# Will this change to a Trainium2 kernel pass its check?

The kernel runs 3 model parts in a row (unet, mamba780, pythia1b) on the 8 cores of one Trainium2 chip. It is written with Tile and Bass and kept as a source tree under src/, which a build step joins into one file. The check builds it, runs it in the instruction-level simulator with the race detector on, and compares the outputs with a reference. The source before the change passes.

## The change

~~~diff
--- a/src/pythia/ffn.py
+++ b/src/pythia/ffn.py
@@ -5,9 +5,9 @@
 def up(k, bank, blocks):
     s, pe = k.sb, k.pe
     pe.wait_ge(k.sem("pn.m"), 4)
-    for load in (L_UP0, L_UP1):
+    for j in blocks:
+        load = L_UP0 if j < UP // 2 else L_UP1
         pe.wait_ge(ring(k, load), TURN * (load // RING + 1))
-    for j in blocks:
         for ch in range(CHUNKS):
             mm = pe.matmul(bank[:, TOK * j : TOK * j + TOK], s["wup"][:, ch, 128 * j : 128 * j + 128], s["hm"][:, ch], start=(ch == 0), stop=(ch == 15))
     if UP - 1 in blocks:
--- a/src/pythia/plan.py
+++ b/src/pythia/plan.py
@@ -29,8 +29,8 @@
     past = k.ins["pythia1b_v_past"].rearrange("b o s e -> s (b o) e")
     return [_thirds(k.sb[f"pw{x}"], _rows(k.ins[f"pythia1b_w_{x}"]), (0, 6, 11, 16)) for x in "kqv"] + [_thirds(k.sb["vp"], past, (0, 8, 16, 24))]
 def up(k, half):
-    cuts = (0, 3, 6, 8) if half == 0 else (8, 11, 14, 16)
-    return [_thirds(k.sb["wup"], _rows(k.ins["pythia1b_w_up"]), cuts)]
+    cols = slice(512 * half, 512 * half + 512)
+    return [_thirds(k.sb["wup"][:, :, cols], _rows(k.ins["pythia1b_w_up"])[:, :, cols], (0, 6, 11, 16))]
 def last(k):
     o, dn = _rows(k.ins["pythia1b_w_o"]), _rows(k.ins["pythia1b_w_down"])
     w = k.sb["pwo"]
--- a/src/schedule.py
+++ b/src/schedule.py
@@ -52,7 +52,6 @@
     stream.issue(k, mamba.L_O, mamba.output_loads(k))
     stream.issue(k, pythia.L_K, pythia.attention(k))
     stream.issue(k, pythia.L_UP0, pythia.up(k, 0))
-    stream.issue(k, pythia.L_UP1, pythia.up(k, 1))
 def mamba_layer(k, y0):
     b = k.ps
     k.pe.wait_ge(k.sem("pk.ac"), 6)
@@ -123,6 +122,7 @@
     load_table(k, SQRT)
     k.sp.wait_ge(k.sem("mo.xp"), 1)
     k.sp.wait_ge(k.sem("mg.r24"), 64)
+    stream.issue(k, pythia.L_UP1, pythia.up(k, 1))
     stream.issue(k, pythia.L_PO, pythia.last(k))
     m_output.sum24(k, b[6], b[7])
     rows.partial_pe(k, 0, b[3])
~~~

## Review

The diff moves the issue of pythia.L_UP1 in src/schedule.py from the early group of stream.issue calls to a place after the waits on mo.xp and mg.r24. This read of src/schedule.py is to show what stands before and after the old place: which engine work and which other loads lie there?

~~~text
$ cat -n src/schedule.py | sed -n '36,115p'
36	    mamba.dt_loads(k)
37	    prep.columns(k, k.ps[7])
38	    prep.diagonals(k)
39	    warm(k, 18, k.ps[5])
40	    attention.run(k, p_prep.dmas)
41	    conv.send(k, 3, "gB", 256)
42	    prep.gains(k)
43	    prep.repeats(k)
44	    k.pe.wait_ge(k.sem("un.h"), 8)
45	    warm(k, 14, k.ps[5])
46	    output.project(k)
47	    p_prep.columns(k, k.ps[5])
48	    p_prep.keys(k, (k.ps[0], k.ps[1]), k.ps[7])
49	def mamba_stream(k, y0):
50	    after_gather(k, 4)
51	    output.own_rows(k, y0)
52	    stream.issue(k, mamba.L_O, mamba.output_loads(k))
53	    stream.issue(k, pythia.L_K, pythia.attention(k))
54	    stream.issue(k, pythia.L_UP0, pythia.up(k, 0))
55	    stream.issue(k, pythia.L_UP1, pythia.up(k, 1))
56	def mamba_layer(k, y0):
57	    b = k.ps
58	    k.pe.wait_ge(k.sem("pk.ac"), 6)
59	    output.turn_rows(k)
60	    norm.squares(k)
61	    proj.first(k, (b[3], b[1], b[2]))
62	    proj.dt(k, b[0])
63	    norm.sums(k, b[7])
64	    proj.channels(k, b[4], 512)
65	    decay.steps(k, b[0])
66	    proj.channels(k, b[5], 640)
67	    decay.cumulate(k, b[0])
68	    decay.fades(k, 0, b[7])
69	    norm.spread(k, b[6])
70	    m_conv.pad(k)
71	    decay.fades(k, 1, b[0])
72	    for x in (2, 0, 1, 3, 4):
73	        m_conv.scale(k, x)
74	    decay.fades(k, 2, b[7])
75	    m_conv.taps(k, 0)
76	    decay.fades(k, 3, b[0])
77	    m_conv.taps(k, 1)
78	    decay.fades(k, 4, b[7])
79	    proj.gate(k, b[6], 2, "mn.dv", 2)
80	    gate.copy_z(k, 2, b[6])
81	    k.pool.wait_ge(k.sem("mj.pe"), 6)
82	    rows.residual(k)
83	    output.send_rows(k, y0)
84	    rows.repeat(k)
85	    for x in (2, 3, 4):
86	        m_conv.taps(k, x)
87	    load_table(k, SILU)
88	    for x in range(5):
89	        m_conv.activate(k, x)
90	    ssd.link(k, b[7])
91	    proj.gate(k, b[6], 1, "mg.z", 1)
92	    gate.copy_z(k, 1, b[6])
93	    ssd.turn(k)
94	    ssd.values(k)
95	    k.pe.wait_ge(k.sem("mf.ac"), 16)
96	    proj.gate(k, b[6], 0, "mg.z", 2)
97	    gate.copy_z(k, 0, b[6])
98	    gate.silu(k, 2)
99	    k.pe.wait_ge(k.sem("mf.ac"), 18)
100	    ssd.states(k, b[7], b[0])
101	    for c in (1, 0):
102	        gate.silu(k, c)
103	    ssd.inside(k, 2, b[4])
104	    ssd.carried(k, 2, b[7])
105	    gate.gate(k, 2, b[4])
106	    ssd.inside(k, 1, b[5])
107	    ssd.carried_pe(k, 1, b[0])
108	    ssd.inside(k, 0, b[3])
109	    gate.turn(k, 2, b[6])
110	    ssd.carried_dve(k, 1, b[0])
111	    m_output.partial24(k, b[7])
112	    k.pe.wait_ge(k.sem("mg.t"), 2)
113	    k.pe.wait_ge(k.sem("ms.dv"), 13)
114	    m_output.residual_rows(k, b[4], b[6])
115	    m_output.residual_turn(k, b[0])
~~~

Lines 49 to 55 showed the old place: L_UP1 follows L_O, L_K and L_UP0 in mamba_stream, ahead of mamba_layer, of which lines 56 to 115 were printed; the new place was not yet in those lines. This read goes on in src/schedule.py to the second hunk: what stands around the waits on mo.xp and mg.r24, and where does pythia's up run after them?

~~~text
$ cat -n src/schedule.py | sed -n '116,185p'
116	    for c, bank, out in ((1, b[5], b[1]), (0, b[3], b[2])):
117	        gate.gate(k, c, bank)
118	        gate.turn(k, c, out)
119	    rows.squares_send(k)
120	    p_prep.gains(k)
121	def pythia_layer(k):
122	    b = k.ps
123	    load_table(k, SQRT)
124	    k.sp.wait_ge(k.sem("mo.xp"), 1)
125	    k.sp.wait_ge(k.sem("mg.r24"), 64)
126	    stream.issue(k, pythia.L_PO, pythia.last(k))
127	    m_output.sum24(k, b[6], b[7])
128	    rows.partial_pe(k, 0, b[3])
129	    p_norm.mean(k, b[7])
130	    p_norm.variance(k, b[7])
131	    rows.partial_pe(k, 1, b[4])
132	    load_table(k, EXP)
133	    p_norm.affine(k, 0, "ha")
134	    p_norm.affine(k, 1, "hm")
135	    p_output.begin(k)
136	    for i, bank in enumerate((b[7], b[0], b[1])):
137	        p_qkv.project(k, i, bank)
138	    p_qkv.finish(k, (b[7], b[0], b[1]), b[2])
139	    p_attention.scores(k, b[2], b[0])
140	    p_attention.softmax(k, b[0])
141	    ffn.up(k, b[6], range(0, 4))
142	    rows.partial_pe(k, 2, b[5])
143	    k.pe.wait_ge(k.sem("pq.dv"), 4)
144	    p_attention.turn(k, b[1], b[2])
145	    p_attention.mix(k, b[7])
146	    ffn.up(k, b[6], range(4, 8))
147	    load_table(k, GELU)
148	    m_output.squares_scale(k)
149	    rows.partial_send(k, 0, (b[3], b[4], b[5]))
150	    ffn.gelu(k, b[6])
151	    p_output.partial(k, b[0])
152	    p_output.send(k, b[0])
153	    k.sp.wait_ge(k.sem("un.own"), 16)
154	    on_rank0_wait(k, "un.rows", GAIN)
155	def last_rows(k, y1):
156	    b = k.ps
157	    rows.rounded(k, k.pe, 0)
158	    for x in range(3, 9):
159	        rows.partial_pe(k, x, b[x - 2])
160	    rows.partial_send(k, 1, (b[1], b[2], b[3]))
161	    rows.partial_send(k, 2, (b[4], b[5], b[6]))
162	    rows.finish(k, 0, b[7])
163	    rows.send(k, y1, 0)
164	    p_output.reduce_dve(k)
165	    rows.rounded(k, k.pe, 1)
166	    p_output.rows(k, b[1])
167	    rows.finish(k, 1, b[2])
168	    rows.send(k, y1, 1)
169	    rows.finish(k, 2, b[3])
170	    rows.send(k, y1, 2)
171	    k.sp.wait_ge(k.sem("mo.own"), 16 * 9)
172	    on_rank0_wait(k, "mo.rows", 3 * GAIN)
173	    k.pool.wait_ge(k.sem("po.y"), 16)
174	    k.pool.wait_ge(k.sem("agl"), PIECES * 5)
175	    k.pool.wait_ge(k.sem("mg.l"), 16 * 8)
176	    k.pool.wait_ge(k.sem("mr.l"), 16 * 3)
177	    sends_done(k, 4)
178	def store(k, i, dram):
179	    with k.tc.If(k.rank(k.sp) == 0):
180	        k.nc.sync.dma_start(out=k.outs[i], in_=dram[:, :])
181	def run(k):
182	    arena.place(k, unet.PLAN)
183	    arena.place(k, mamba.PLAN)
184	    arena.place(k, pythia.PLAN)
185	    arena.banks(k)
~~~

The lines showed sp's waits on mo.xp and mg.r24 at lines 124 and 125, after which the diff puts the issue of L_UP1, and ffn.up called at lines 141 and 146 with blocks 0-3 and 4-7. The call in the diff is stream.issue, together with ring, TURN and RING: where are these defined and which loads use which ring number over src/?

~~~text
$ grep -rnE '\bissue\(|def ring|\bring\(|\bTURN\b|\bRING\b|L_UP[01]|L_PO|L_K\b|L_O\b' src
src/mamba/output.py:2:from src.common.stream import RING, TURN, ring
src/mamba/output.py:4:from src.mamba.plan import L_O
src/mamba/output.py:37:    pe.wait_ge(ring(k, L_O), TURN * (L_O // RING + 1))
src/mamba/plan.py:32:L_Z, L_ZX, L_U, L_UX, L_BC, L_BCX, L_KP, L_O = range(FIRST, FIRST + 8)
src/mamba/prep.py:3:from src.common.stream import RING, TURN, ring
src/mamba/prep.py:61:        v.wait_ge(ring(k, i), TURN * (i // RING + 1))
src/pythia/output.py:2:from src.common.stream import RING, TURN, ring
src/pythia/output.py:4:from src.pythia.plan import L_DN0, L_DN1, L_PO
src/pythia/output.py:14:    pe.wait_ge(ring(k, L_PO), TURN * (L_PO // RING + 1))
src/pythia/output.py:20:        pe.wait_ge(ring(k, load), TURN * (load // RING + 1))
src/pythia/plan.py:20:L_K, L_Q, L_V, L_VP, L_UP0, L_UP1, L_PO, L_DN0, L_DN1 = range(MAMBA_LOADS, MAMBA_LOADS + 9)
src/pythia/attention.py:2:from src.common.stream import RING, TURN, ring
src/pythia/attention.py:50:    pe.wait_ge(ring(k, L_VP), TURN * (L_VP // RING + 1))
src/pythia/ffn.py:2:from src.common.stream import RING, TURN, ring
src/pythia/ffn.py:4:from src.pythia.plan import L_UP0, L_UP1
src/pythia/ffn.py:8:    for load in (L_UP0, L_UP1):
src/pythia/ffn.py:9:        pe.wait_ge(ring(k, load), TURN * (load // RING + 1))
src/pythia/qkv.py:2:from src.common.stream import RING, TURN, ring
src/pythia/qkv.py:4:from src.pythia.plan import L_K, L_Q, L_V
src/pythia/qkv.py:5:WEIGHTS = (("pwq", L_Q), ("pwk", L_K), ("pwv", L_V))
src/pythia/qkv.py:10:    pe.wait_ge(ring(k, load), TURN * (load // RING + 1))
src/pythia/prep.py:2:from src.common.stream import RING, TURN, ring
src/pythia/prep.py:32:    pe.wait_ge(ring(k, L_KP), TURN * (L_KP // RING + 1))
src/schedule.py:14:    stream.issue(k, 0, weights[0 : unet.L_C2])
src/schedule.py:25:    stream.issue(k, unet.L_C2, weights[unet.L_C2 : unet.L_QS])
src/schedule.py:28:    stream.issue(k, unet.L_QS, weights[unet.L_QS :])
src/schedule.py:33:    stream.issue(k, mamba.L_Z, mamba.loads(k))
src/schedule.py:34:    stream.issue(k, pythia.L_KP, pythia.early(k))
src/schedule.py:52:    stream.issue(k, mamba.L_O, mamba.output_loads(k))
src/schedule.py:53:    stream.issue(k, pythia.L_K, pythia.attention(k))
src/schedule.py:54:    stream.issue(k, pythia.L_UP0, pythia.up(k, 0))
src/schedule.py:55:    stream.issue(k, pythia.L_UP1, pythia.up(k, 1))
src/schedule.py:126:    stream.issue(k, pythia.L_PO, pythia.last(k))
src/common/stream.py:1:RING = 8
src/common/stream.py:2:TURN = 48
src/common/stream.py:3:def ring(k, i):
src/common/stream.py:4:    return k.sem(f"w{i % RING}")
src/common/stream.py:5:def issue(k, first, loads):
src/common/stream.py:8:        if i >= RING:
src/common/stream.py:9:            k.sp.wait_ge(ring(k, i), TURN * (i // RING))
(54 lines in all)
~~~

The grep showed ring in src/common/stream.py choosing semaphore w{i % RING} with RING 8 and TURN 48, the pythia load numbers in src/pythia/plan.py line 20, and the issue loop waiting on sp at lines 8 and 9. This read of src/common/stream.py asks: which engines start the parts of a load, and what does each wait on?

~~~text
$ cat -n src/common/stream.py | sed -n '1,40p'
1	RING = 8
2	TURN = 48
3	def ring(k, i):
4	    return k.sem(f"w{i % RING}")
5	def issue(k, first, loads):
6	    for i, parts in enumerate(loads, first):
7	        assert len(parts) == 3
8	        if i >= RING:
9	            k.sp.wait_ge(ring(k, i), TURN * (i // RING))
10	        for dst, src in parts:
11	            k.sp.dma_start(out=dst, in_=src).then_inc(ring(k, i), 16)
~~~

The same grep named src/pythia/plan.py, the file of the second hunk of the diff, as the place of the load numbers at line 20. This read asks: at which offsets do wup and its neighbours lie, and what shapes do _rows and _thirds give?

~~~text
$ cat -n src/pythia/plan.py | sed -n '1,60p'
1	from src.common.arena import pack
2	from src.common.kernel import BF, F32, P
3	from src.mamba.plan import L_KP, LOADS as MAMBA_LOADS
4	from src.pythia.config import CHUNKS, HEAD, NROWS, OWN, TOK, UP
5	PLAN = pack("PK", 0, [("kT", (P, 2, TOK, 128), BF), ("pwq", (P, CHUNKS, HEAD), BF), ("pwk", (P, CHUNKS, HEAD), BF), ("pwv", (P, CHUNKS, HEAD), BF),
6	                      ("vp", (P, TOK, HEAD), BF)])
7	PLAN += pack("MA", 0, [("kp", (P, TOK, HEAD), BF)])
8	PLAN += pack("UW", 0, [("wup", (P, CHUNKS, 128 * UP), BF)])
9	PLAN += [("wdown", (P, UP, 2048), BF, "MW", 0), ("pwo", (P, 2, 2048), BF, "MW", 32768)]
10	PLAN += pack("SPARE", 3712, [("prow", (NROWS, 128), BF), ("pcol", (P, NROWS), F32), ("rot", (64, 64), BF)])
11	PLAN += pack("UA", 1280, [("y2row", (TOK, 2048), BF)])
12	PLAN += pack("UA", 6400, [
13	    ("xT", (P, CHUNKS, TOK), BF), ("ha", (P, CHUNKS, TOK), BF), ("hm", (P, CHUNKS, TOK), BF), ("pgain", (P, 4, CHUNKS, TOK), BF), ("pt1", (P, CHUNKS, TOK), BF),
14	    ("xf", (P, OWN, TOK), F32), ("xsq", (P, OWN, TOK), BF), ("xh", (P, OWN, TOK), BF), ("rsb", (P, TOK), F32), ("lnm", (P, TOK), F32), ("lnr", (P, TOK), F32),
15	    ("dgs", (TOK, TOK), F32), ("qk", (P, 2, 2, TOK), BF), ("vT", (P, 2, TOK), F32), ("prod", (P, 2, TOK), F32), ("sS", (P, TOK), F32),
16	    ("pe1", (TOK, 130), BF), ("pT", (P, TOK), BF), ("dg2", (TOK, 2, TOK), F32), ("rp", (P, 2, TOK), F32), ("mixT", (P, 2, TOK), BF),
17	    ("upb", (P, UP, TOK), F32), ("hid", (P, UP, TOK), BF), ("eye8", (P, 128), BF)])
18	PLAN += pack("MA", 0, [("rv", (P, 8, 2 * TOK), F32), ("po", (P, CHUNKS, TOK), F32), ("ysl", (P, 2, TOK), F32),
19	                          ("y2s", (TOK, HEAD), BF), ("smx", (TOK, 4), F32)])
20	L_K, L_Q, L_V, L_VP, L_UP0, L_UP1, L_PO, L_DN0, L_DN1 = range(MAMBA_LOADS, MAMBA_LOADS + 9)
21	def _thirds(dst, src, cuts):
22	    return [(dst[:, a:b], src[:, a:b]) for a, b in zip(cuts, cuts[1:])]
23	def _rows(x):
24	    return x.rearrange("(k p) n -> p k n", p=128)
25	def early(k):
26	    past = k.ins["pythia1b_k_past"].rearrange("b o s e -> s (b o) e")
27	    return [_thirds(k.sb["kp"], past, (0, 8, 16, 24))]
28	def attention(k):
29	    past = k.ins["pythia1b_v_past"].rearrange("b o s e -> s (b o) e")
30	    return [_thirds(k.sb[f"pw{x}"], _rows(k.ins[f"pythia1b_w_{x}"]), (0, 6, 11, 16)) for x in "kqv"] + [_thirds(k.sb["vp"], past, (0, 8, 16, 24))]
31	def up(k, half):
32	    cuts = (0, 3, 6, 8) if half == 0 else (8, 11, 14, 16)
33	    return [_thirds(k.sb["wup"], _rows(k.ins["pythia1b_w_up"]), cuts)]
34	def last(k):
35	    o, dn = _rows(k.ins["pythia1b_w_o"]), _rows(k.ins["pythia1b_w_down"])
36	    w = k.sb["pwo"]
37	    out = [[(w[:, 0], o[:, 0]), (w[:, 1, 0:1024], o[:, 1, 0:1024]), (w[:, 1, 1024:2048], o[:, 1, 1024:2048])]]
38	    return out + [_thirds(k.sb["wdown"], dn, cuts) for cuts in ((0, 2, 3, 4), (4, 6, 7, 8))]
~~~

The lines showed that sp starts the parts of each load, from load 8 on after a wait for the load eight numbers earlier, that wup fills UW from 0, and that L_UP0 wrote chunks 0-7 but now writes columns of all 16 chunks. Hazards: a live tile in the upper half of UW, the ring counts, sp blocking, the pe wait. src/mamba/plan.py line 32 gives the numbers: what does LOADS hold, and which mamba tiles lie in UW?

~~~text
$ cat -n src/mamba/plan.py | sed -n '1,66p'
1	from concourse import bass
2	from src.common.arena import pack
3	from src.common.kernel import BF, F32, P
4	from src.mamba.config import BC, CH, CHUNKS, DT, DT_END, EXTRA, LAST, MINE, ROWS, U, WIDTH, Z
5	from src.unet.plan import LOADS as UNET_LOADS
6	KC = CHUNKS + EXTRA
7	PLAN = pack("CONST", 4096, [("tri", (P, 128), F32), ("ones_f", (P, 128), F32), ("mask4", (P, 512), BF), ("mask_f", (P, 512), F32)])
8	PLAN += pack("MW", 0, [("win", (P, KC, WIDTH), BF)])
9	PLAN += pack("CONST", 1632, [("tri_bf", (P, 128), BF), ("dah", (P, 18), BF), ("dal", (P, 18), BF), ("gT24", (P, 3, 32), BF)])
10	PLAN += pack("MO", 0, [("wor", (P, 3, CH), BF)])
11	PLAN += pack("UG", 0, [("rx", (ROWS, 3, CH), BF), ("r24", (96, 2, CH), BF), ("link", (P, 384), BF), ("put2", (P, 2, 128), BF), ("pb", (P, 2, CH), BF),
12	                       ("ssg24", (LAST, 8), F32), ("ssg", (P, 8, 3), F32)])
13	PLAN += pack("UG", 9216, [("yb", (P, 3, 512), BF)])
14	PLAN += pack("UG", 15360, [("p24", (96, 512), BF)])
15	PLAN += pack("MA", 7680, [("rb", (P, 3, CH), BF)])
16	PLAN += pack("UA", 6400, [
17	    ("E", (P, 18, 128), BF), ("vald", (P, 3, MINE), BF), ("vald2", (P, 2, MINE), BF), ("S1", (P, MINE), BF), ("S2", (P, MINE), BF),
18	    ("ysum", (P, 2, MINE), F32)])
19	PLAN += pack("UA", 19456, [("wcol", (P, 10), BF), ("pick", (P, 80), BF)])
20	PLAN += pack("UA", 2560, [("xrow", (LAST, CH), BF), ("xres", (P, 12, LAST), BF)])
21	PLAN += pack("MA", 0, [("sq", (P, CHUNKS, 384), BF)])
22	PLAN += pack("MA", 0, [("sz", (P, 3, MINE), BF), ("mg", (P, 3, MINE), BF), ("gT", (P, 3, 384), BF), ("sqj", (P, MINE), BF)])
23	PLAN += pack("MA", 7680, [("Rb", (P, 384), F32), ("uS", (P, 5, 392), BF), ("valT", (P, 3, 384), BF), ("putT", (P, 384), BF), ("getT", (P, 384), BF)])
24	PLAN += pack("MA", 16992, [
25	    ("dg", (P, 20, 128), BF), ("dskip", (P, 3, 128), BF), ("mvrow", (17, 128), BF), ("trow", (4, 640), BF), ("brow3", (1, 18), BF),
26	    ("gcol", (P, 17), F32), ("tapc", (P, 20), F32), ("b18", (P, 18), F32), ("skc", (P, 3), F32), ("rst", (P, 3), F32),
27	    ("dx", (P, 18), F32), ("dl", (P, 18), F32), ("dt", (P, 18), F32), ("da", (P, 18), F32), ("na", (P, 6), F32), ("nrl", (P, 18), F32),
28	    ("tot", (P, 18), F32), ("er", (P, 18), F32), ("de", (P, 18), F32), ("et", (P, 18), F32), ("ssq", (P, 3), F32),
29	    ("rs", (P, 3), F32), ("rs24", (24, 1), F32), ("pickx", (P, 80), F32)])
30	PLAN += pack("UG", 12288, [("pb2", (P, CH), BF)])
31	FIRST = UNET_LOADS
32	L_Z, L_ZX, L_U, L_UX, L_BC, L_BCX, L_KP, L_O = range(FIRST, FIRST + 8)
33	LOADS = FIRST + 8
34	def _rows(dst, src):
35	    by = src.rearrange("(r q) n -> r q n", q=160)
36	    return [(dst[:, 0:8], src.rearrange("(r q) n -> q r n", q=160)[0:128])] + [(dst[:, 8 + h], by[:, 128 + h : 160 : 2]) for h in range(2)]
37	def _extra(dst, src):
38	    last = src[1408:1440].rearrange("(c h) n -> c h n", h=2)
39	    return [(dst[:, 10], src[1280:1408]), (dst[0:96, 11], src[1440:1536]), (dst[0:16, 12:14], last)]
40	def loads(k):
41	    win, w = k.sb["win"], {x: k.ins[f"mamba780_w_{x}"] for x in "zu"}
42	    mine = w["u"][:, bass.ds(k.rank(k.sp) * MINE, MINE)]
43	    out = []
44	    for at, n, src in ((Z, MINE, w["z"]), (U, MINE, mine), (BC, 256, w["u"][:, 3072:3328])):
45	        out += [_rows(win[:, :, at : at + n], src[0:1280]), _extra(win[:, :, at : at + n], src)]
46	    return out
47	def dt_loads(k):
48	    dst, src = k.sb["win"][:, :, DT:DT_END], k.ins["mamba780_w_dt"]
49	    for out, in_ in _rows(dst, src[0:1280]) + _extra(dst, src):
50	        k.pool.dma_start(out=out, in_=in_).then_inc(k.sem("w.dt"), 16)
51	def output_loads(k):
52	    by = k.ins["mamba780_w_o"].rearrange("(m p) n -> p m n", p=128)
53	    return [[(k.sb["wor"][:, m], by[:, m]) for m in range(3)]]
54	def vectors(k):
55	    s, ins = k.sb, {x: k.ins[f"mamba780_{x}"] for x in ("g_a", "taps", "dt_bias", "a_log", "skip", "g_o")}
56	    g, r = ins["g_a"], s["mvrow"]
57	    by = g[0:1280].rearrange("(r q) -> r q", q=160)
58	    out = [(r[0:8, :], by[:, 0:128], False)]
59	    out += [(r[8 + h : 9 + h, :].rearrange("o (r c) -> o r c", r=8), by[:, 128 + h : 160 : 2].unsqueeze(0), True) for h in range(2)]
60	    out += [(r[10:11, :], g[1280:1408].unsqueeze(0), False), (r[11:12, 0:96], g[1440:1536].unsqueeze(0), False)]
61	    out += [(r[12 + h : 13 + h, 0:16], g[1408 + h : 1440 : 2].unsqueeze(0), True) for h in range(2)]
62	    out += [(r[14:17, :], ins["g_o"].rearrange("(m p) -> m p", p=128), False)]
63	    mine = ins["taps"][:, bass.ds(k.rank(k.act) * MINE, MINE)]
64	    out += [(s["trow"][:, 0:384], mine, False), (s["trow"][:, 384:640], ins["taps"][:, 3072:3328], False)]
65	    return out + [(s["brow3"][:, 6 * i : 6 * i + 6], ins[x].unsqueeze(0), False) for i, x in enumerate(("dt_bias", "a_log", "skip"))]
~~~

The plan puts wup in UW and pythia's numbers follow mamba's; who else shares UW is not yet shown. This grep takes the names from the diff and the plan: over the whole of src/, which lines place tiles in UW, define FIRST, LOADS and UP, move mo.xp or mg.r24, or touch wup?

~~~text
$ grep -rnE '"UW"|\bwup\b|mo\.xp|mg\.r24|"pn\.m"|\bFIRST\b|\bLOADS\b|\bUP\b|CHUNKS =|TOK\b.*=.*[0-9]|def after_gather|"w\{|f"w' src
src/mamba/config.py:6:CHUNKS = 10
src/mamba/output.py:11:    mm.then_inc(k.sem("mo.xp"), 1)
src/mamba/output.py:13:    a.wait_ge(k.sem("mo.xp"), 1)
src/mamba/output.py:25:    mm.then_inc(k.sem("mo.xp"), 1)
src/mamba/output.py:26:    a.wait_ge(k.sem("mo.xp"), 2)
src/mamba/output.py:46:    how = dict(remote_sem=k.sem("mg.r24"), local_sem=k.sem("mg.l"))
src/mamba/output.py:58:    pe.wait_ge(k.sem("mg.r24"), 64)
src/mamba/output.py:64:    v.wait_ge(k.sem("mg.r24"), 64)
src/mamba/plan.py:5:from src.unet.plan import LOADS as UNET_LOADS
src/mamba/plan.py:31:FIRST = UNET_LOADS
src/mamba/plan.py:32:L_Z, L_ZX, L_U, L_UX, L_BC, L_BCX, L_KP, L_O = range(FIRST, FIRST + 8)
src/mamba/plan.py:33:LOADS = FIRST + 8
src/pythia/norm.py:34:    s, v, done = k.sb, k.dve, k.sem(("pn.h", "pn.m")[i])
src/pythia/config.py:1:TOK, CH, PAST, HEAD, FF = 24, 2048, 128, 256, 8192
src/pythia/config.py:2:CHUNKS = CH // 128
src/pythia/config.py:4:UP = FF // 8 // 128
src/pythia/output.py:3:from src.pythia.config import B_DOWN, B_O, CHUNKS, HEAD, TOK, UP
src/pythia/output.py:23:        for j in range(UP):
src/pythia/output.py:25:                           stop=(j == UP - 1), skip_group_check=True)
src/pythia/plan.py:3:from src.mamba.plan import L_KP, LOADS as MAMBA_LOADS
src/pythia/plan.py:4:from src.pythia.config import CHUNKS, HEAD, NROWS, OWN, TOK, UP
src/pythia/plan.py:8:PLAN += pack("UW", 0, [("wup", (P, CHUNKS, 128 * UP), BF)])
src/pythia/plan.py:9:PLAN += [("wdown", (P, UP, 2048), BF, "MW", 0), ("pwo", (P, 2, 2048), BF, "MW", 32768)]
src/pythia/plan.py:17:    ("upb", (P, UP, TOK), F32), ("hid", (P, UP, TOK), BF), ("eye8", (P, 128), BF)])
src/pythia/plan.py:33:    return [_thirds(k.sb["wup"], _rows(k.ins["pythia1b_w_up"]), cuts)]
src/pythia/attention.py:13:            mm = pe.matmul(bank_t[:, b : b + 1], s["kT"][:, m, b], qk[:, 0, m, b : b + 1], start=(b + m == 0), stop=(b == TOK - 1 and m == 1), skip_group_check=True)
src/pythia/attention.py:19:        pe.matmul(bank[0:TOK, PAST : PAST + 1], s["prod"][:, m], s["ones_f"][:, 0:1], start=(m == 0), stop=(m == 1))
src/pythia/attention.py:25:    v.tensor_reduce(mx[:, 0:1], bank[0:TOK, 0 : PAST + 1], AXIS.X, ALU.max, negate=True).then_inc(dv, 1)
src/pythia/attention.py:27:    a.activation(s["pe1"][:, 0 : PAST + 1], bank[0:TOK, 0 : PAST + 1], ACT.Exp, bias=mx[:, 0:1], accum_out=mx[:, 1:2]).then_inc(k.sem("pa.ac"), 1)
src/pythia/attention.py:58:    src = bank[:, 0 : 2 * TOK].rearrange("p (m t) -> p m t", m=2)
src/pythia/ffn.py:3:from src.pythia.config import B_UP, CHUNKS, TOK, UP
src/pythia/ffn.py:7:    pe.wait_ge(k.sem("pn.m"), 4)
src/pythia/ffn.py:12:            mm = pe.matmul(bank[:, TOK * j : TOK * j + TOK], s["wup"][:, ch, 128 * j : 128 * j + 128], s["hm"][:, ch], start=(ch == 0), stop=(ch == 15))
src/pythia/ffn.py:13:    if UP - 1 in blocks:
src/pythia/ffn.py:18:    bias = s["pcol"][:, B_UP : B_UP + UP].unsqueeze(2).to_broadcast([128, UP, TOK])
src/pythia/ffn.py:19:    v.tensor_tensor(s["upb"][:], bank[:, 0 : TOK * UP].rearrange("p (j t) -> p j t", t=TOK), bias, ALU.add).then_inc(k.sem("pf.dv"), 1)
src/pythia/qkv.py:13:            mm = pe.matmul(bank[:, TOK * m : TOK * m + TOK], s[w][:, ch, 128 * m : 128 * m + 128], s["ha"][:, ch], start=(ch == 0), stop=(ch == 15))
src/pythia/qkv.py:21:        return v.tensor_tensor(out, banks[i][:, 0 : 2 * TOK].rearrange("p (m t) -> p m t", m=2), bias, ALU.add)
src/pythia/qkv.py:27:    v.tensor_copy(qk[0 : 2 * ROT, :, 0, :], bank_r[0 : 2 * ROT, 0 : 2 * TOK].rearrange("p (i t) -> p i t", i=2)).then_inc(dv, 1)
src/schedule.py:9:def after_gather(k, n):
(55 lines in all)
~~~

The plan lines placed wup alone in UW for mamba and pythia, 16 chunks of 1024 columns of 2 bytes; LOADS is FIRST plus 8, and FIRST is UNET_LOADS. Which unet tiles lie in UW was not shown. This grep over src/unet asks, from the import of src.unet.plan: where are UW, PLAN and LOADS set, and which readers use tiles there?

~~~text
$ grep -rnE 'UW|PLAN|LOADS|L_[A-Z0-9]+ *[,=]|pack\(|free|ring\(' src/unet
src/unet/output.py:9:    k.pe.wait_ge(ring(k, L_O), TURN * (L_O // RING + 1))
src/unet/plan.py:4:PLAN = [
src/unet/plan.py:10:    ("wc1", (P, CHUNKS, 3, MINE), BF, "UW", 0),
src/unet/plan.py:11:    ("wc2", (P, CHUNKS, 3, MINE), BF, "UW", 9600),
src/unet/plan.py:12:    ("wq", (P, CHUNKS, 192), BF, "UW", 19200),
src/unet/plan.py:13:    ("wk", (P, CHUNKS, 192), BF, "UW", 23040),
src/unet/plan.py:14:    ("wv", (P, CHUNKS, MINE), BF, "UW", 26880),
src/unet/plan.py:15:    ("wo", (P, CHUNKS, MINE), BF, "UW", 30080),
src/unet/plan.py:57:L_C1, L_C2, L_Q, L_QS, L_K, L_KS, L_V, L_VS, L_O = 0, 3, 6, 7, 8, 9, 10, 11, 12
src/unet/plan.py:58:LOADS = 13
src/unet/plan.py:75:    assert len(out) == LOADS
src/unet/conv.py:7:from src.unet.plan import L_C1, L_C2
src/unet/conv.py:13:            pe.wait_ge(ring(k, i), TURN * (i // RING + 1))
src/unet/conv.py:59:    convolve(k, 0, k.sb["wc1"], L_C1, k.sb["gA"], k.ps[4], k.ps[5], load.vectors)
src/unet/conv.py:71:    convolve(k, 1, k.sb["wc2"], L_C2, k.sb["gB"], k.ps[2], k.ps[3])
src/unet/qkv.py:5:from src.unet.plan import L_K, L_KS, L_Q, L_QS, L_V, L_VS
src/unet/qkv.py:8:    k.pe.wait_ge(ring(k, i), TURN * (i // RING + 1))
~~~

An earlier grep showed after_gather at src/schedule.py line 9, and lines 49 to 54 put it ahead of L_O, L_K and L_UP0 with argument 4. This read of the start of src/schedule.py asks: what does after_gather wait for, on which engine, and which earlier loads and unet steps stand ahead of it?

~~~text
$ cat -n src/schedule.py | sed -n '1,48p'
1	from src.common import arena, stream
2	from src.common.exchange import GAIN, PIECES, arrival, on_rank0_wait, sends_done
3	from src.common.kernel import BF
4	from src.common.warm import warm
5	from src.common.tables import EXP, GELU, SILU, SQRT, load_table
6	from src.mamba import conv as m_conv, decay, gate, norm, output as m_output, plan as mamba, prep, proj, rows, ssd
7	from src.pythia import attention as p_attention, ffn, norm as p_norm, output as p_output, plan as pythia, prep as p_prep, qkv as p_qkv
8	from src.unet import attention, conv, load, output, plan as unet
9	def after_gather(k, n):
10	    k.sp.wait_ge(arrival(k, n, "B"), 16 * (n // 2 + 1))
11	def unet_layer(k):
12	    load.dmas(k)
13	    weights = unet.loads(k)
14	    stream.issue(k, 0, weights[0 : unet.L_C2])
15	    load.turn(k)
16	    prep.columns_begin(k)
17	    prep.masks(k)
18	    conv.block1(k)
19	    load.late_dmas(k)
20	    k.act.wait_ge(arrival(k, 0, "B"), 16)
21	    prep.dmas(k)
22	    warm(k, 22, k.ps[7])
23	    conv.convolve1(k)
24	    after_gather(k, 0)
25	    stream.issue(k, unet.L_C2, weights[unet.L_C2 : unet.L_QS])
26	    conv.block2(k)
27	    after_gather(k, 1)
28	    stream.issue(k, unet.L_QS, weights[unet.L_QS :])
29	    warm(k, 20, k.ps[0])
30	    conv.convolve2(k)
31	    conv.block3(k)
32	    after_gather(k, 2)
33	    stream.issue(k, mamba.L_Z, mamba.loads(k))
34	    stream.issue(k, pythia.L_KP, pythia.early(k))
35	    k.pool.wait_ge(arrival(k, 2, "B"), 32)
36	    mamba.dt_loads(k)
37	    prep.columns(k, k.ps[7])
38	    prep.diagonals(k)
39	    warm(k, 18, k.ps[5])
40	    attention.run(k, p_prep.dmas)
41	    conv.send(k, 3, "gB", 256)
42	    prep.gains(k)
43	    prep.repeats(k)
44	    k.pe.wait_ge(k.sem("un.h"), 8)
45	    warm(k, 14, k.ps[5])
46	    output.project(k)
47	    p_prep.columns(k, k.ps[5])
48	    p_prep.keys(k, (k.ps[0], k.ps[1]), k.ps[7])
~~~

The grep over src/unet showed wc1 to wo in UW from 0 to 30080 onward; FIRST is 13, so L_UP0 is 25 and L_UP1 26; after_gather is an sp wait on arrival "B". What arrival and its senders guarantee, and whether regions UW and others overlap, is open. This grep over src/common, from the arena and exchange imports, asks: how are regions and tiles placed, and who increments arrival?

~~~text
$ grep -rnE 'UW|UA|UG|PK|def |pool|tile\(|arrival|sem\(|wait_ge|SIZE|REGION|sort|then_inc' src/common
src/common/warm.py:1:def warm(k, n, bank):
src/common/arena.py:4:SIZES = dict(CONST=8192, UW=33280, UG=23040, UA=19968, MO=9216, PK=49152, MA=27648, MW=29568, YT=7680, SPARE=4960)
src/common/arena.py:6:for _name, _size in SIZES.items():
src/common/arena.py:10:def pack(region, byte, tensors):
src/common/arena.py:18:    assert byte <= SIZES[region], (region, name, byte)
src/common/arena.py:20:def place(k, plan):
src/common/arena.py:23:def banks(k):
src/common/arena.py:27:def section(k, name, dram=(), engines=("pe", "act", "dve", "pool", "sp")):
src/common/arena.py:31:        tiles = [t[:] for t in (*(k.sb[n] for n in sorted(k.sb.touched)), *(k.ps[i] for i in sorted(k.ps.touched)), *dram)]
src/common/arena.py:33:            fin = k.sem(f"{name}.{e}")
src/common/arena.py:34:            getattr(k, e).nop().then_inc(fin, 1)
src/common/stream.py:3:def ring(k, i):
src/common/stream.py:4:    return k.sem(f"w{i % RING}")
src/common/stream.py:5:def issue(k, first, loads):
src/common/stream.py:9:            k.sp.wait_ge(ring(k, i), TURN * (i // RING))
src/common/stream.py:11:            k.sp.dma_start(out=dst, in_=src).then_inc(ring(k, i), 16)
src/common/tables.py:2:def load_table(k, name):
src/common/project.py:1:from src.common.exchange import arrival
src/common/project.py:3:def pieces(k, n, value, cut, width, products):
src/common/project.py:4:    def part(product, chunks, a, b, first, last):
src/common/project.py:9:            mm.then_inc(done, 1)
src/common/project.py:10:    k.pe.wait_ge(arrival(k, n, "A"), value)
src/common/project.py:13:    k.pe.wait_ge(arrival(k, n, "F"), 2 * value)
src/common/project.py:16:    k.pe.wait_ge(arrival(k, n, "B"), value)
src/common/project.py:19:def whole(k, bank, lhs, rhs, done):
src/common/project.py:22:    mm.then_inc(done, 1)
src/common/project.py:23:def folded(k, bank, lhs, rhs, done):
src/common/project.py:27:    mm.then_inc(done, 1)
src/common/consts.py:2:def groups_table(size=40):
src/common/consts.py:7:def first_table():
src/common/consts.py:9:def second_table():
src/common/consts.py:11:def pick_table():
src/common/exchange.py:4:def arrival(k, n, piece):
src/common/exchange.py:5:    return k.sem(f"ag{n % 2}{piece}")
src/common/exchange.py:6:def gather160(k, n, buf, col, wide, fold, cut):
src/common/exchange.py:9:    send = k.pool.remote_dma_broadcast_einops
src/common/exchange.py:10:    def straight(piece, a, b):
src/common/exchange.py:11:        send(buf[:, 0:8, col + a : col + b], wide[:, a:b], repeat="R p t -> S p R t", remote_sem=arrival(k, n, piece), local_sem=k.sem("agl"))
src/common/exchange.py:16:             remote_sem=arrival(k, n, "F"), local_sem=k.sem("agl"))
src/common/exchange.py:18:def engines(rank):
(101 lines in all)
~~~

An earlier grep pointed to src/mamba/output.py for the increments of mo.xp at lines 11 and 25 and for the use of mg.r24 at lines 46, 58 and 64. The new sp position hangs on both counts. This read asks: who raises them, and does that work need anything that pe does at or after ffn.up?

~~~text
$ cat -n src/mamba/output.py | sed -n '1,72p'
1	from src.common.kernel import ACT, ALU, AXIS, BF
2	from src.common.stream import RING, TURN, ring
3	from src.mamba.config import EPS, INNER, LAST
4	from src.mamba.plan import L_O
5	def residual_rows(k, bank_a, bank_b):
6	    s, pe, a = k.sb, k.pe, k.act
7	    wide, fold, eye, x = bank_a[:].bitcast(BF), bank_b[:].bitcast(BF), s["eye_bf"], s["xrow"]
8	    for ch in range(10):
9	        dst = wide[0:LAST, 128 * ch : 128 * ch + 128] if ch < 8 else fold[0:LAST, 128 * (ch - 8) : 128 * (ch - 7)]
10	        mm = pe.transpose(dst, s["yT"][:, ch, 384 - LAST : 384], eye[:])
11	    mm.then_inc(k.sem("mo.xp"), 1)
12	    by = x[:, 0:1280].rearrange("p (r q) -> p r q", q=160)
13	    a.wait_ge(k.sem("mo.xp"), 1)
14	    a.copy(by[:, :, 0:128], wide[0:LAST, 0:1024].rearrange("p (r q) -> p r q", q=128))
15	    for h in range(2):
16	        a.copy(by[:, :, 128 + h : 160 : 2], fold[0:LAST, 128 * h : 128 * h + 128].rearrange("p (r c) -> p r c", r=8)).then_inc(k.sem("mo.x"), 1)
17	    a.wait_ge(k.sem("mo.x"), 2)
18	    a.copy(x[:, 1280:1536], x[:, 0:256]).then_inc(k.sem("mo.x"), 1)
19	def residual_turn(k, bank):
20	    s, pe, a, eye, x = k.sb, k.pe, k.act, k.sb["eye_bf"], k.sb["xrow"]
21	    turned = bank[:].bitcast(BF)[:, 0 : 12 * LAST]
22	    pe.wait_ge(k.sem("mo.x"), 3)
23	    for ch in range(12):
24	        mm = pe.transpose(turned[:, LAST * ch : LAST * ch + LAST], x[:, 128 * ch : 128 * ch + 128], eye[0:LAST, 0:LAST])
25	    mm.then_inc(k.sem("mo.xp"), 1)
26	    a.wait_ge(k.sem("mo.xp"), 2)
27	    a.copy(s["xres"][:].rearrange("p c t -> p (c t)"), turned).then_inc(k.sem("mo.x"), 1)
28	def scale(k, out, sums, dv, value, pool):
29	    v = k.dve
30	    v.tensor_reduce(out, sums, AXIS.X, ALU.add).then_inc(dv, 1)
31	    v.wait_ge(dv, value - 1)
32	    v.tensor_scalar(out, out, 1.0 / INNER, EPS, ALU.mult, ALU.add).then_inc(dv, 1)
33	    k.pool.wait_ge(dv, value)
34	    k.pool.tensor_tensor(out, out, k.sb["neghalf"][0 : out.shape[0], 0 : out.shape[1]], ALU.pow).then_inc(pool, 1)
35	def partial24(k, bank):
36	    s, pe, a, p = k.sb, k.pe, k.act, k.pool
37	    pe.wait_ge(ring(k, L_O), TURN * (L_O // RING + 1))
38	    pe.wait_ge(k.sem("mg.t"), 1)
39	    for m in range(3):
40	        for n in range(3):
41	            mm = pe.matmul(bank[32 * n : 32 * n + 32, :], s["gT24"][:, m], s["wor"][:, m, 512 * n : 512 * n + 512], start=(m == 0), stop=(m == 2),
42	                           tile_position=(0, 32 * n))
43	    mm.then_inc(k.sem("mo.pe24"), 1)
44	    a.wait_ge(k.sem("mo.pe24"), 1)
45	    a.copy(s["p24"][:], bank[0:96, :]).then_inc(k.sem("mo.p24"), 1)
46	    how = dict(remote_sem=k.sem("mg.r24"), local_sem=k.sem("mg.l"))
47	    p.wait_ge(k.sem("mg.sq"), 1)
48	    p.remote_dma_broadcast_einops(s["ssg24"][:].unsqueeze(2), s["ssq"][128 - LAST : 128, 2:3], repeat="R p i -> S p R i", **how)
49	    p.wait_ge(k.sem("mo.p24"), 1)
50	    for n in range(3):
51	        dst = s["r24"][:, :, 512 * n : 512 * n + 512]
52	        p.remote_dma_broadcast_einops(dst, s["p24"][32 * n : 32 * n + LAST, :], repeat="R (h a) c -> S (R a) h c", sizes={"h": 2}, **how)
53	def squares_scale(k):
54	    k.dve.wait_ge(k.sem("mr.s"), 16)
55	    scale(k, k.sb["rs"][:], k.sb["ssg"][:].rearrange("p r i -> p i r"), k.sem("mr.dv"), 2, k.sem("mr.pool"))
56	def sum24(k, bank, bank_s):
57	    s, pe, v, dv = k.sb, k.pe, k.dve, k.sem("mo.dv24")
58	    pe.wait_ge(k.sem("mg.r24"), 64)
59	    for ch in range(12):
60	        for h in range(2):
61	            mm = pe.matmul(bank[:, LAST * ch : LAST * ch + LAST], s["r24"][:, h, 128 * ch : 128 * ch + 128], s["pick"][0:96, 32 + 24 * h : 56 + 24 * h],
62	                           start=(h == 0), stop=(h == 1))
63	    mm.then_inc(k.sem("mo.pe24"), 1)
64	    v.wait_ge(k.sem("mg.r24"), 64)
65	    v.tensor_reduce(s["rs24"][:], s["ssg24"][:], AXIS.X, ALU.add).then_inc(dv, 1)
66	    v.wait_ge(dv, 1)
67	    v.tensor_scalar(s["dgs"][:], s["eye"][0:LAST, 0:LAST], s["rs24"][:], None, ALU.mult).then_inc(dv, 1)
68	    pe.wait_ge(dv, 2)
69	    pe.matmul(bank_s[:, 0:LAST], s["ones_f"][0:LAST, :], s["dgs"][:]).then_inc(k.sem("mo.pe24"), 1)
70	    v.wait_ge(k.sem("mo.pe24"), 3)
71	    v.tensor_scalar(s["rsb"][:], bank_s[:, 0:LAST], 1.0 / INNER, EPS, ALU.mult, ALU.add).then_inc(dv, 1)
72	    k.act.wait_ge(dv, 3)
~~~

The common lines gave UW 33280 bytes and arrival as ag{n%2}{piece}; the rest of the arena was not shown. In mamba's output.py, mo.xp is raised by pe and mg.r24 by pool sends; sum24's pe wait stands ahead of ffn.up. Still open: wo in UW under the new L_UP0. This read of src/unet/output.py, found at its line 9, asks: what comes between pe's read of wo and gather 4?

~~~text
$ cat -n src/unet/output.py | sed -n '1,60p'
1	from src.common.exchange import gather160, to_rank0
2	from src.common.kernel import ALU, BF
3	from src.common.project import folded, pieces
4	from src.common.stream import RING, TURN, ring
5	from src.unet.config import BO, COL, MINE
6	from src.unet.plan import L_O
7	def project(k):
8	    v, s, o, y, g, w, vec = k.dve, k.sb, k.sem("un.o"), k.sem("un.y"), k.sb["gB"], k.sb["wo"], k.sb["vec"]
9	    k.pe.wait_ge(ring(k, L_O), TURN * (L_O // RING + 1))
10	    pieces(k, 3, 32, 256, 512, [(k.ps[2], lambda ch: w[:, ch, 0:128], lambda ch, a, b: g[:, ch, COL + a : COL + b], o)])
11	    folded(k, k.ps[3], lambda ch: w[:, ch, 128:160], lambda ch, j: g[:, ch, COL + 128 * j : COL + 128 * j + 128], o)
12	    v.wait_ge(o, 1)
13	    v.scalar_tensor_tensor(s["x0"][:], k.ps[2][:], vec[:, BO, 0:1], s["xn0"][:], ALU.add, ALU.add).then_inc(y, 1)
14	    v.wait_ge(o, 2)
15	    v.scalar_tensor_tensor(s["x1"][:], k.ps[3][:, 0:128], vec[:, BO, 1:2], s["xn1"][:], ALU.add, ALU.add).then_inc(y, 1)
16	    k.pool.wait_ge(y, 2)
17	    gather160(k, 4, s["yT"], 0, s["x0"][:, 0:384], s["x1"], 256)
18	def turn_rows(k):
19	    pe, v, s, o, y = k.pe, k.dve, k.sb, k.sem("un.o"), k.sem("un.y")
20	    bank, eye = k.ps[0][:].bitcast(BF), s["eye_bf"]
21	    pe.wait_ge(y, 2)
22	    for i in range(4):
23	        pe.transpose(bank[:, 128 * i : 128 * i + 128], s["x0"][:, 128 * i : 128 * i + 128], eye[:])
24	    pe.transpose(bank[:, 512:640], s["x1"][:], eye[:]).then_inc(o, 1)
25	    v.wait_ge(o, 3)
26	    v.tensor_copy(s["xt"][:, :, 0:128], bank[:, 0:512].rearrange("p (i c) -> p i c", i=4)).then_inc(y, 1)
27	    v.tensor_copy(s["xt"][:, :, 128:160], bank[:, 512:640].rearrange("p (j c) -> p j c", j=4)).then_inc(y, 1)
28	def rows_view(dram):
29	    return dram.rearrange("(i p) c -> p i c", p=128)
30	def own_rows(k, dram):
31	    k.sp.wait_ge(k.sem("un.y"), 4)
32	    k.sp.dma_start(out=rows_view(dram)[:, :, 0:MINE], in_=k.sb["xt"][:]).then_inc(k.sem("un.own"), 16)
33	def send_rows(k, dram):
34	    k.pool.wait_ge(k.sem("un.y"), 4)
35	    to_rank0(k, lambda r: [(rows_view(dram)[:, :, MINE * r : MINE * r + MINE], k.sb["xt"][:])], "un.rows")
~~~

The lines showed that wo is read by pe in project, that dve waits un.o 2 and pool un.y 2 before gather 4, and that own_rows holds sp on un.y 4, which dve raises in turn_rows after waiting for un.o 3. So sp passes line 51 after pe's reads of wo. Not shown: the rest of src/common/arena.py, the section code. What does the check of the changed kernel print?

## Verdict

1. The change cuts wup by columns: L_UP0 fills columns 0-511 of all 16 chunks, L_UP1 columns 512-1023, and L_UP1 is issued after schedule.py:124-125. Before, ffn.up waited for both loads at once.
2. Unwritten read: block j reads columns 128*j to 128*j+127. Blocks 0-3 end at 511 and wait for L_UP0; blocks 4-7 wait for L_UP1. The cuts 0, 6, 11, 16 cover all chunks. Closed.
3. Heaviest risk: L_UP0 now reaches the upper half of UW, where wo starts at 30080 (unet/plan.py:15). Sp passes own_rows (schedule.py:51) before it, which waits un.y 4; dve raises that after pe's turn_rows, which follows project on pe (unet/output.py:7-32). Closed for wo; earlier readers of wq, wk, wv on pe likely precede it too.
4. Ring counts: FIRST is 13, so L_UP0 is 25 and L_UP1 26. L_UP1 uses w2 and waits 144, pe waits 192. Issue order 25, 26, 27 is unchanged. Closed.
5. Deadlock: mo.xp comes from pe at schedule.py:114; mg.r24 64 is already awaited by pe in sum24 (line 127), before ffn.up at 141. Partial24 stands at 111. No wait runs back to L_UP1. Closed.
6. Still open: section code and the rest of the arena were not read. L_PO was already issued at the new place, so the weight is small. Likely outcome: passes.

Forecast: passes.

## The check

~~~text
tile_stack_unet_mamba780_pythia1b.py: 37 modules, 1812 lines
Relative error of output 0 in the simulator: 2.764e-03
Relative error of output 1 in the simulator: 4.701e-03
Relative error of output 2 in the simulator: 5.452e-03
1 passed
~~~

## What the pass rests on

The run passed, with relative errors 2.764e-03, 4.701e-03 and 5.452e-03. It does not show which order holds the change up. The candidate is the choice of load in ffn.up, since L_UP1 now starts late and blocks 4-7 read its columns on pe. Does the check fail when these blocks wait for L_UP0 alone, and with which message?

In ffn.up, blocks 4-7 wait on the ring semaphore of L_UP1, load 26, before pe reads columns 512-1023 of wup. The change issues that load after the waits at lines 124 and 125 of src/schedule.py, so its writes come late. With L_UP0 chosen for every block, pe still meets its count for load 25, but nothing in the lines read orders its matmuls of blocks 4-7 after the writes of load 26. The race detector should likely report pe's reads of wup against those DMA writes.

~~~diff
--- a/src/pythia/ffn.py
+++ b/src/pythia/ffn.py
@@ -6,7 +6,7 @@
     s, pe = k.sb, k.pe
     pe.wait_ge(k.sem("pn.m"), 4)
     for j in blocks:
-        load = L_UP0 if j < UP // 2 else L_UP1
+        load = L_UP0
         pe.wait_ge(ring(k, load), TURN * (load // RING + 1))
         for ch in range(CHUNKS):
             mm = pe.matmul(bank[:, TOK * j : TOK * j + TOK], s["wup"][:, ch, 128 * j : 128 * j + 128], s["hm"][:, ch], start=(ch == 0), stop=(ch == 15))
~~~

The build should accept the kernel, and the simulator should stop with a RaceCondition on wup between a matmul of pe in ffn.up and a DMA write of L_UP1; less likely, an uninitialized read of wup comes first.

~~~text
tile_stack_unet_mamba780_pythia1b.py: 37 modules, 1812 lines
E   concourse.bass_interp.WorkerRaceCondition: Worker process crashed during simulation: 1 (exit code 1), 2 (exit code 1), 3 (exit code 1), 4 (exit code 1), 5 (exit code 1), 6 (exit code 1), 7 (exit code 1), 8 (exit code 1)
E   Worker 1 raised bass_rust.RaceCondition: Single-core race (core 0)
E   READ(timed_kernel/wup_216) without proper synchronization with prior op WRITE(timed_kernel/wup_216) that updates w2 to 160, but this READ only waited on w2 >= 144. The prior op is SDMA packets on HWDGE queue of SP (qSPDynamicHW) engines 0,1,2,3,4,5,6,7,8,9,10,11,12,13,14,15 (#81 on engine 0).
E   Prior Instruction I-2502 :  SP DMACopy wait:S[w2]>=144 out=[dt.bfloat16@timed_kernel/wup_216_set+512:[[16384, 128], [1024, 6], [1, 512]]] in=[dt.bfloat16@pythia1b_w_up_set+512:[[1024, 128], [131072, 6], [1, 512]]] queue=qSPDynamicHW mode=Copy oob_is_err=True cce_op=AluOpType.bypass single_packet=False ant_dge_precooked=True  update:S[w2]+=16 layer=timed_kernel
E   Current Instruction I-2957 :  PE Matmult wait:S[w1]>=192 out=[dt.float32@bank6_set+96:[[512, 128], [1, 24]]] in=[dt.bfloat16@timed_kernel/hm_225_set:[[384, 128], [1, 24]], dt.bfloat16@timed_kernel/wup_216_set+512:[[16384, 128], [1, 128]]] start_tensor_calc=True stop_tensor_calc=False tile_size=(128, 128) tile_position=(0, 0)  layer=timed_kernel
E   Prior WRITE AP: PhysicalAccessPattern(ap=[[16384, 128], [1024, 6], [1, 512]], offset=512, dtype=dt.bfloat16, dynamic_ap_info=None, memref='timed_kernel/wup_216', memsetref='timed_kernel/wup_216_set', shape_register=None, bass_ap=None)
E   Current READ AP: PhysicalAccessPattern(ap=[[16384, 128], [1, 128]], offset=512, dtype=dt.bfloat16, dynamic_ap_info=None, memref='timed_kernel/wup_216', memsetref='timed_kernel/wup_216_set', shape_register=None, bass_ap=None)
E   Shadow view of prior WRITE:1883
E   Shadow view of current READ:2395
E   Prior Instruction Traceback:
E     File "test_sim_stack_unet_mamba780_pythia1b.py", line 1161, in test_tile_stack_unet_mamba780_pythia1b
E       _rtest()
E     File "test_sim_stack_unet_mamba780_pythia1b.py", line 867, in test_tile_stack_unet_mamba780_pythia1b
E       _ret = tile_stack_unet_mamba780_pythia1b_kernel(tc, ins, outs)
E     File "src/main.py:9, in tile_stack_unet_mamba780_pythia1b_kernel
E       schedule__run(common_kernel__Kernel(tc, ins, outs))
E     File "src/schedule.py:193, in schedule__run
E       schedule__pythia_layer(k)
E     File "src/schedule.py:125, in schedule__pythia_layer
E       common_stream__issue(k, pythia_plan__L_UP1, pythia_plan__up(k, 1))
E     File "src/common/stream.py:11, in common_stream__issue
E       k.sp.dma_start(out=dst, in_=src).then_inc(common_stream__ring(k, i), 16)
E   Current Instruction Traceback:
E     File "test_sim_stack_unet_mamba780_pythia1b.py", line 1161, in test_tile_stack_unet_mamba780_pythia1b
E       _rtest()
E     File "test_sim_stack_unet_mamba780_pythia1b.py", line 867, in test_tile_stack_unet_mamba780_pythia1b
E       _ret = tile_stack_unet_mamba780_pythia1b_kernel(tc, ins, outs)
E     File "src/main.py:9, in tile_stack_unet_mamba780_pythia1b_kernel
E       schedule__run(common_kernel__Kernel(tc, ins, outs))
E     File "src/schedule.py:193, in schedule__run
E       schedule__pythia_layer(k)
E     File "src/schedule.py:146, in schedule__pythia_layer
E       pythia_ffn__up(k, b[6], range(4, 8))
E     File "src/pythia/ffn.py:12, in pythia_ffn__up
E       mm = pe.matmul(bank[:, pythia_config__TOK * j : pythia_config__TOK * j + pythia_config__TOK], s["wup"][:, ch, 128 * j : 128 * j + 128], s["hm"][:, ch], start=(ch == 0), stop=(ch == 15))
E   caused by RuntimeError: in instruction I-2957: OpDebugInfo(OpDebugInfoData { op_name: None, tensorizer_id: None, filename: Some("tile_stack_unet_mamba780_pythia1b.py"), lineno: Some(950), bass_funcname: Some("pythia_ffn__up"), kernel_name: Some("test_tile_stack_unet_mamba780_pythia1b:timed_kernel"), 
E   (The other workers' errors are in this exception's `raised`, and on stderr.)
1 failed
~~~

## Why

src/pythia/plan.py, as changed, makes L_UP0 write columns 0-511 of wup and L_UP1 columns 512-1023. In src/pythia/ffn.py, pe waits for L_UP0 before blocks 0-3 and for L_UP1 before blocks 4-7, so each block's wait matches the columns it reads; this version passed. With L_UP0 chosen for every block, the run stopped with RaceCondition: a pe matmul of ffn.up, waiting for w1 at 192, read wup from column 512, while the first part of L_UP1 raises w2 to 160 and that read was ordered only to w2 144. The runs do not isolate what keeps L_UP0's wider write clear of wo in UW. Pattern: ffn.up held where pe awaited every load that writes what the block reads, and failed where blocks 4-7 awaited L_UP0 alone while L_UP1 wrote their columns.

Read before the verdict: src/schedule.py:36-115, src/schedule.py:116-185, src/common/stream.py:1-40, src/pythia/plan.py:1-60, src/mamba/plan.py:1-66, src/schedule.py:1-48, src/mamba/output.py:1-72, src/unet/output.py:1-60.
